# Will this change to a Trainium2 kernel pass its check?

The kernel runs 3 model parts in a row (unet, mamba780, pythia1b) on the 8 cores of one Trainium2 chip. It is written with Tile and Bass and kept as a source tree under src/, which a build step joins into one file. The check builds it, runs it in the instruction-level simulator with the race detector on, and compares the outputs with a reference. The source before the change passes.

## The change

~~~diff
--- a/src/mamba/config.py
+++ b/src/mamba/config.py
@@ -11,5 +11,5 @@
 }
 GA, TV, TP, PARAM_ROWS = 0, 12, 24, 32
 ORDER = (2, 0, 1)
-PG, Z, DT, U, WO, END = 32, 38, 44, 50, 56, 57
+PG, Z, DT, U, WO, END = 32, 38, 44, 51, 57, 58
 
--- a/src/mamba/weights.py
+++ b/src/mamba/weights.py
@@ -1,6 +1,6 @@
 from concourse import bass
 from src.common import stream
-from src.mamba.config import GA, PG, TP, TV
+from src.mamba.config import GA, PG, TP, TV, U
 def by_tiles(dst, src):
     head = src[0:1280].rearrange("(r x) c -> r x c", x=160)
     yield dst[:, 0:8], head[:, 0:128].rearrange("r x c -> x r c")
@@ -9,16 +9,19 @@
     yield dst[:, 10], src[1280:1408]
     yield dst[0:96, 11], src[1440:1536]
     yield dst[96:128, 11], src[1408:1440]
-def run(kit):
+def inputs(kit):
     m, ins, core = kit.m, kit.ins, kit.core["sync"]
-    u, at = ins["mamba780_w_u"], PG
+    at = PG
     for dst, src in (
-        (m["mpg"], u[:, 3072:3328]),
+        (m["mpg"], ins["mamba780_w_u"][:, 3072:3328]),
         (m["mz"][:, :, 0:384], ins["mamba780_w_z"]),
         (m["mz"][:, :, 384:390], ins["mamba780_w_dt"][:, bass.ds(core * 6, 6)]),
-        (m["mu"], u[:, bass.ds(core * 384, 384)]),
     ):
         at = stream.issue(kit, at, by_tiles(dst, src))
+    return at
+def rest(kit):
+    m, ins, core = kit.m, kit.ins, kit.core["sync"]
+    at = stream.issue(kit, U, by_tiles(m["mu"], ins["mamba780_w_u"][:, bass.ds(core * 384, 384)]))
     wo = ins["mamba780_w_o"].rearrange("(r p k) c -> p r (k c)", p=128, k=3)
     return stream.issue(kit, at, [(m["mwo"].rearrange("p (r k) c -> p r (k c)", k=3), wo)])
 PARAM_LOADS = 6 + 2 + 4
--- a/src/pythia/config.py
+++ b/src/pythia/config.py
@@ -17,5 +17,5 @@
 }
 PARAMS = (("g_a", 16), ("b_a", 16), ("g_m", 16), ("b_m", 16), ("b_o", 16), ("b_down", 16), ("b_up", 8))
 GA, BA, GM, BM, BO, BD, BU = 0, 16, 32, 48, 64, 80, 96
-K, V, QKV, UP, OUT, DOWN, END = 57, 58, 59, 62, 66, 67, 71
+K, V, QKV, UP, OUT, DOWN, END = 50, 58, 59, 62, 66, 67, 71
 
--- a/src/schedule.py
+++ b/src/schedule.py
@@ -19,9 +19,10 @@
     weights.projections(kit, "kq")
     stream.hold(kit, recv[2], 112)
     weights.projections(kit, "v")
-    at = mamba_weights.run(kit)
+    at = mamba_weights.inputs(kit)
+    pythia_weights.cache(kit, "pK", at)
     stream.hold(kit, recv[4], 16)
-    pythia_weights.cache(kit, "pK", at)
+    mamba_weights.rest(kit)
     stream.hold(kit, recv[5], 48)
     pythia_weights.cache(kit, "pV", V)
     pythia_weights.first(kit)
--- a/src/unet/conv.py
+++ b/src/unet/conv.py
@@ -9,18 +9,21 @@
 def bias(kit, out, row, cols, width, **flags):
     ones = kit.m["ones"][0 : row.shape[0], 0:1].to_broadcast([row.shape[0], width])
     return kit.nc.tensor.matmul(out, row[:, cols], ones, **flags)
-def part(kit, w, row, ps, lo, hi, tiles, residual, silu=None):
+def part(kit, w, row, ps, lo, hi, tiles, residual, silu=None, load=None):
     nc, m, s = kit.nc, kit.m, kit.s
     if tiles[0] == 0:
-        if silu is not None:
+        if load is not None:
             nc.tensor.wait_ge(s.act, silu + 1)
         bias(kit, ps, row, slice(0, 128), hi - lo, start=True, stop=False)
-    for t in tiles:
-        if silu is not None:
-            nc.tensor.wait_ge(s.act, silu + share.chunk(t))
-        for j, slot in enumerate(taps(t)):
-            stop = t == 9 and j == 2 and not residual
-            mm = nc.tensor.matmul(ps, w[:, slot, 0:128], m["hp"][:, t, 1 + lo + j : 1 + hi + j], start=False, stop=stop)
+    order = [(t, j) for t in tiles for j in range(3)] if load is None else [(t, j) for j in range(3) for t in tiles]
+    for t, j in order:
+        if load is not None:
+            if j == 0:
+                nc.tensor.wait_ge(s.act, silu + share.chunk(t))
+            if t == 0:
+                nc.tensor.wait_ge(s.ring[(load + 2 * j) % 8], 16 * ((load + 2 * j) // 8 + 1))
+        stop = (t, j) == (9, 2) and not residual
+        mm = nc.tensor.matmul(ps, w[:, taps(t)[j], 0:128], m["hp"][:, t, 1 + lo + j : 1 + hi + j], start=False, stop=stop)
     if residual and tiles[-1] == 9:
         for b in range(lo // 128, (hi + 127) // 128):
             a, z = max(lo, 128 * b), min(hi, 128 * b + 128)
@@ -50,9 +53,9 @@
     banks = [kit.ps[i] for i in BANKS[rnd - 1]]
     p0, p1, rem = banks[0][:, 0:cut], banks[2][:, 0 : 512 - cut], banks[3][0:32]
     pe.wait_ge(s.par[1], 112)
-    for i in range(6):
+    part(kit, w, row, p0, 0, cut, range(10), residual, n.act - 8, load).then_inc(s.pe)
+    for i in (1, 3, 5):
         pe.wait_ge(s.ring[(load + i) % 8], 16 * ((load + i) // 8 + 1))
-    part(kit, w, row, p0, 0, cut, range(10), residual, n.act - 8).then_inc(s.pe)
     rest(kit, w, banks[1], n.act - 4)
     part(kit, w, row, p1, cut, 512, range(4), residual)
     pe.wait_ge(s.dve, n.dve + 3)
--- a/src/unet/weights.py
+++ b/src/unet/weights.py
@@ -24,10 +24,10 @@
         loads.append((dst[:, 24 + 2 * j : 26 + 2 * j], rows[:, 128:160].rearrange("r (k t) c -> r k (t c)", t=2)))
     loads = [(d.rearrange("p t c -> p (t c)"), s) for d, s in loads]
     if at == C1:
-        at = stream.issue(kit, at, loads[:2])
+        at = stream.issue(kit, at, loads[:4])
         biases(kit)
         stream.hold(kit, kit.s.recv[0], 32)
-        loads = loads[2:]
+        loads = loads[4:]
     return stream.issue(kit, at, loads)
 def convs(kit):
     begin(kit)
~~~

## Review

The diff reorders the conv matmuls of the first part() call from tile-major to tap-major and waits on the ring for load+2*j per tap. Starting from the hunks in src/unet/conv.py: which weight slots does taps(t)[j] name for each j, and which semaphores guard them?

~~~text
$ cat -n src/unet/conv.py | sed -n '1,80p'
1	from src.common import exchange, groupnorm, groups
2	from src.common import pe as pe_warm
3	from src.unet import share
4	from src.unet.config import B2, B3, C1, C2, EPS, G2, G3
5	BANKS = ((5, 6, 7, 0, 1), (2, 3, 4, 5, 6))
6	IDLE = (2, 7)
7	def taps(t):
8	    return [8 * j + t if t < 8 else 16 + 2 * j + t for j in range(3)]
9	def bias(kit, out, row, cols, width, **flags):
10	    ones = kit.m["ones"][0 : row.shape[0], 0:1].to_broadcast([row.shape[0], width])
11	    return kit.nc.tensor.matmul(out, row[:, cols], ones, **flags)
12	def part(kit, w, row, ps, lo, hi, tiles, residual, silu=None):
13	    nc, m, s = kit.nc, kit.m, kit.s
14	    if tiles[0] == 0:
15	        if silu is not None:
16	            nc.tensor.wait_ge(s.act, silu + 1)
17	        bias(kit, ps, row, slice(0, 128), hi - lo, start=True, stop=False)
18	    for t in tiles:
19	        if silu is not None:
20	            nc.tensor.wait_ge(s.act, silu + share.chunk(t))
21	        for j, slot in enumerate(taps(t)):
22	            stop = t == 9 and j == 2 and not residual
23	            mm = nc.tensor.matmul(ps, w[:, slot, 0:128], m["hp"][:, t, 1 + lo + j : 1 + hi + j], start=False, stop=stop)
24	    if residual and tiles[-1] == 9:
25	        for b in range(lo // 128, (hi + 127) // 128):
26	            a, z = max(lo, 128 * b), min(hi, 128 * b + 128)
27	            mm = nc.tensor.matmul(ps[:, a - lo : z - lo], m["xo"][:, b, 0:128], m["identb"][:, a % 128 : a % 128 + z - a], start=False, stop=z == hi)
28	    return mm
29	def rest(kit, w, ps, silu):
30	    nc, m, s = kit.nc, kit.m, kit.s
31	    i = 0
32	    for t in range(10):
33	        nc.tensor.wait_ge(s.act, silu + share.chunk(t))
34	        for j, slot in enumerate(taps(t)):
35	            g = groups.group(i)
36	            mm = nc.tensor.matmul(ps[g], w[:, slot, 128:160], m["hp"][:, t, 1 + j : 513 + j], start=i < 4, stop=i >= 26)
37	            i += 1
38	    mm.then_inc(s.pe)
39	def total(kit, row, out, residual):
40	    nc, m, s = kit.nc, kit.m, kit.s
41	    nc.tensor.matmul(out, m["sel4"], m["rp"], start=True, stop=False)
42	    for b in range(4 if residual else 0):
43	        nc.tensor.matmul(out[:, 128 * b : 128 * b + 128], m["xo"][:, b, 128:160], m["identb"], start=False, stop=False)
44	    bias(kit, out, row, slice(128, 160), 512, start=False, stop=True).then_inc(s.pe)
45	def run(kit, n, rnd, name, load, residual):
46	    nc, m, s = kit.nc, kit.m, kit.s
47	    v, pe, a, g = nc.vector, nc.tensor, nc.scalar, nc.gpsimd
48	    w, row = m[name], m[name.replace("c", "crow")]
49	    (_, cut), _ = share.parts(rnd)
50	    banks = [kit.ps[i] for i in BANKS[rnd - 1]]
51	    p0, p1, rem = banks[0][:, 0:cut], banks[2][:, 0 : 512 - cut], banks[3][0:32]
52	    pe.wait_ge(s.par[1], 112)
53	    for i in range(6):
54	        pe.wait_ge(s.ring[(load + i) % 8], 16 * ((load + i) // 8 + 1))
55	    part(kit, w, row, p0, 0, cut, range(10), residual, n.act - 8).then_inc(s.pe)
56	    rest(kit, w, banks[1], n.act - 4)
57	    part(kit, w, row, p1, cut, 512, range(4), residual)
58	    pe.wait_ge(s.dve, n.dve + 3)
59	    total(kit, row, rem, residual)
60	    part(kit, w, row, p1, cut, 512, range(4, 10), residual).then_inc(s.pe)
61	    pe_warm.warm(kit, IDLE[rnd - 1], 4)
62	    v.wait_ge(s.sent, n.sent)
63	    v.wait_ge(s.pe, n.pe + 1)
64	    v.tensor_copy(m["hs"][:, 0:cut], p0).then_inc(s.dve)
65	    v.bn_stats(m["bn"][:, 0, 0:6], p0).then_inc(s.dve)
66	    v.wait_ge(s.pe, n.pe + 2)
67	    v.tensor_copy(m["rp"], banks[1]).then_inc(s.dve)
68	    v.wait_ge(s.pe, n.pe + 3)
69	    v.tensor_copy(m["hr"], rem).then_inc(s.dve)
70	    v.bn_stats(m["bn"][0:32, 1, 0:6], rem).then_inc(s.dve)
71	    at = groupnorm.moments(kit, n._replace(dve=n.dve + 5), 1, 1).dve
72	    g.wait_ge(s.credit[0], 16 * rnd)
73	    g.wait_ge(s.dve, n.dve + 1)
74	    share.main(kit, rnd, 0)
75	    g.wait_ge(s.dve, n.dve + 4)
76	    share.rem(kit, rnd, 0)
77	    share.rem(kit, rnd, 1)
78	    a.wait_ge(s.sent, n.sent)
79	    a.wait_ge(s.pe, n.pe + 4)
80	    a.copy(m["hs"][:, cut:512], p1).then_inc(s.act)
~~~

src/unet/conv.py line 8 puts tap j of tiles 0-7 in slots 8j+t and of tiles 8-9 in 24+2j and 25+2j; the reordered part() waits on load+2j alone, with loads 1, 3, 5 awaited after it. Following the src/unet/weights.py hunk: which load writes slots 24 to 29, and where do biases and the recv[0] hold stand?

~~~text
$ cat -n src/unet/weights.py | sed -n '1,45p'
1	from concourse import bass
2	from src.common import stream
3	from src.unet.config import C1, C2, HEAD_PARAMS, PARAMS, ROWS, WK, WQ, WV, X
4	def row(kit, name):
5	    vec = kit.ins["unet_" + name]
6	    return vec if len(vec.shape) == 2 else vec.unsqueeze(0)
7	def begin(kit):
8	    m = kit.m
9	    stream.issue(kit, X, [(m["xo"], kit.ins["unet_x"].rearrange("(b p) c -> p b c", p=128))])
10	    for i, name in enumerate(PARAMS):
11	        kit.nc.scalar.dma_start(out=m["urow"][i : i + 1], in_=row(kit, name)).then_inc(kit.s.par[0], 16)
12	def biases(kit):
13	    q, m = kit.nc.sync, kit.m
14	    for name, dst, i in ROWS:
15	        q.dma_start(out=m[dst][i : i + 1], in_=row(kit, name)).then_inc(kit.s.par[1], 16)
16	    for i, name in enumerate(HEAD_PARAMS):
17	        vec = kit.ins["unet_" + name].rearrange("(t k) -> t k", k=128)
18	        q.dma_start(out=m["hrow"][10 * i : 10 * i + 10], in_=vec).then_inc(kit.s.par[1], 16)
19	def conv(kit, name, at):
20	    dst, loads = kit.m[name], []
21	    for j in range(3):
22	        rows = kit.ins["unet_w_" + name][j].rearrange("(r x) c -> r x c", x=160)
23	        loads.append((dst[:, 8 * j : 8 * j + 8], rows[:, 0:128].rearrange("r (k t) c -> r k (t c)", t=8)))
24	        loads.append((dst[:, 24 + 2 * j : 26 + 2 * j], rows[:, 128:160].rearrange("r (k t) c -> r k (t c)", t=2)))
25	    loads = [(d.rearrange("p t c -> p (t c)"), s) for d, s in loads]
26	    if at == C1:
27	        at = stream.issue(kit, at, loads[:2])
28	        biases(kit)
29	        stream.hold(kit, kit.s.recv[0], 32)
30	        loads = loads[2:]
31	    return stream.issue(kit, at, loads)
32	def convs(kit):
33	    begin(kit)
34	    conv(kit, "c1", C1)
35	    for lane in range(3):
36	        stream.hold(kit, kit.s.recv[lane], 32)
37	    conv(kit, "c2", C2)
38	def heads(kit, name, at):
39	    core, loads = kit.core["sync"], []
40	    for lo, col in ((0, core * 128), (128, core // 4 * 128 + 1024)):
41	        dst = kit.m["w" + name][:, :, lo : lo + 128]
42	        rows = kit.ins["unet_w_" + name][:, bass.ds(col, 128)].rearrange("(r x) c -> r x c", x=160)
43	        loads.append((dst[:, 0:8], rows[:, 0:128].rearrange("r x c -> x r c")))
44	        loads += [(dst[:, 8 + a], rows[:, 128 + 16 * a : 144 + 16 * a]) for a in range(2)]
45	    return stream.issue(kit, at, loads)
~~~

src/unet/weights.py lines 21-24 show load 2j+1 alone writing slots 24+2j and 25+2j, which tiles 8 and 9 of tap j read; biases and the recv[0] hold follow loads[:2] (lines 27-29). Following stream.issue and stream.hold from there: what do ring numbers wait on, and where are ring and par used across src?

~~~text
$ grep -rnE 's\.ring|\bring\b|def issue|def hold|par\[1\]|stream\.(issue|hold)|recv\[' src
src/mamba/proj.py:10:        kit.nc.tensor.wait_ge(kit.s.ring[load % 8], 16 * (load // 8 + 1))
src/mamba/handover.py:10:        nc.tensor.wait_ge(s.recv[6], 48)
src/mamba/weights.py:21:        at = stream.issue(kit, at, by_tiles(dst, src))
src/mamba/weights.py:23:    return stream.issue(kit, at, [(m["mwo"].rearrange("p (r k) c -> p r (k c)", k=3), wo)])
src/mamba/out.py:12:    v.wait_ge(s.recv[LANE[b]], GATHERED[b])
src/mamba/out.py:19:    pe.wait_ge(s.recv[LANE[b]], GATHERED[b])
src/mamba/out.py:20:    pe.wait_ge(s.ring[WO % 8], 16 * (WO // 8 + 1))
src/mamba/prenorm.py:33:        engine.wait_ge(s.recv[5], 48)
src/pythia/norm.py:23:        engine.wait_ge(s.recv[5], 64)
src/pythia/final.py:18:    pe.wait_ge(s.recv[0], 128)
src/pythia/attn.py:11:        pe.wait_ge(s.ring[load % 8], 16 * (load // 8 + 1))
src/pythia/attn.py:101:    nc.tensor.wait_ge(s.ring[V % 8], 16 * (V // 8 + 1))
src/pythia/weights.py:5:    return stream.issue(kit, at, [(kit.m[name], src.rearrange("b one r e -> r (b one) e"))])
src/pythia/weights.py:9:    at = stream.issue(kit, QKV, loads)
src/pythia/weights.py:11:    return stream.issue(kit, at, [(m["pup"][:, 4 * i : 4 * i + 4], src[:, 4 * i : 4 * i + 4]) for i in range(4)])
src/pythia/weights.py:16:    return stream.issue(kit, at, [(m[name], src[name])])
src/pythia/ffn.py:9:        pe.wait_ge(s.ring[load % 8], 16 * (load // 8 + 1))
src/pythia/ffn.py:42:        pe.wait_ge(s.ring[load % 8], 16 * (load // 8 + 1))
src/pythia/ffn.py:50:    pe.wait_ge(s.ring[OUT % 8], 16 * (OUT // 8 + 1))
src/pythia/cache.py:5:    nc.tensor.wait_ge(s.ring[K % 8], 16 * (K // 8 + 1))
src/schedule.py:18:    stream.hold(kit, recv[2], 64)
src/schedule.py:20:    stream.hold(kit, recv[2], 112)
src/schedule.py:23:    stream.hold(kit, recv[4], 16)
src/schedule.py:25:    stream.hold(kit, recv[5], 48)
src/schedule.py:41:        g.wait_ge(s.recv[lane], count)
src/schedule.py:43:    g.wait_ge(s.recv[0], 128)
src/schedule.py:47:        g.wait_ge(s.ring[i], 16 * ((END - 1 - i) // 8 + 1))
src/schedule.py:58:        stream.hold(kit, s.pe, turned)
src/schedule.py:62:            stream.hold(kit, s.pe, n.pe - proj.PE_END + group)
src/schedule.py:68:        stream.hold(kit, s.pe, qkv.pe)
src/common/kit.py:19:        self.ring = [tc.alloc_semaphore(f"ring{i}") for i in range(RING)]
src/common/stream.py:2:def hold(kit, sem, value):
src/common/stream.py:4:def issue(kit, first, loads, engine=None):
src/common/stream.py:5:    q, ring = engine or kit.nc.sync, kit.s.ring
src/common/stream.py:9:            q.wait_ge(ring[i % RING], 16 * (i // RING))
src/common/stream.py:10:        q.dma_start(out=dst, in_=src).then_inc(ring[i % RING], 16)
src/common/exchange.py:4:    kit.nc.gpsimd.remote_dma_broadcast_einops(dst, src, remote_sem=kit.s.recv[lane], local_sem=kit.s.sent, repeat=pattern, sizes=sizes or None)
src/unet/intake.py:13:    nc.tensor.wait_ge(s.ring[X], 16)
src/unet/intake.py:47:    nc.tensor.wait_ge(s.par[1], 112)
src/unet/output.py:9:    pe.wait_ge(s.recv[2], 128)
(57 lines in all)
~~~

src/common/stream.py lines 9-10 make load i wait for ring i%8 at 16*(i//8), the end of load i-8, so load i-1 is not awaited there. From src/schedule.py lines 18-68 in that result: what stands ahead of each hold and load on the sync queue?

~~~text
$ cat -n src/schedule.py | sed -n '1,78p'
1	from src.common import consts, pe, stream
2	from src.common.kit import N
3	from src.mamba import block, handover, out, prenorm, proj
4	from src.mamba import plan as mamba_plan
5	from src.mamba import weights as mamba_weights
6	from src.pythia import block as pythia_block
7	from src.pythia import cache, norm
8	from src.pythia import plan as pythia_plan
9	from src.pythia import weights as pythia_weights
10	from src.pythia.config import END, OUT, V
11	from src.unet import attn, conv, intake, output, weights
12	from src.unet import plan as unet_plan
13	GRANTS = 8
14	ROWS = [*consts.ROWS, *unet_plan.ROWS, *mamba_plan.ROWS, *pythia_plan.ROWS]
15	def early_loads(kit):
16	    recv = kit.s.recv
17	    weights.convs(kit)
18	    stream.hold(kit, recv[2], 64)
19	    weights.projections(kit, "kq")
20	    stream.hold(kit, recv[2], 112)
21	    weights.projections(kit, "v")
22	    at = mamba_weights.run(kit)
23	    stream.hold(kit, recv[4], 16)
24	    pythia_weights.cache(kit, "pK", at)
25	    stream.hold(kit, recv[5], 48)
26	    pythia_weights.cache(kit, "pV", V)
27	    pythia_weights.first(kit)
28	def unet(kit, n):
29	    n = consts.build(kit, n)
30	    early_loads(kit)
31	    n = intake.run(kit, n)
32	    n = conv.first(kit, n, mamba_weights.params)
33	    n = conv.second(kit, n, pythia_weights.parameters)
34	    n = attn.run(kit, n)
35	    pe.warm(kit, 2, 16)
36	    n = output.run(kit, n)
37	    return cache.turn(kit, n, range(6), (2, 6))
38	def settle(kit, n):
39	    g, s = kit.nc.gpsimd, kit.s
40	    for lane, count in ((5, 64), (6, 64), (7, 16)):
41	        g.wait_ge(s.recv[lane], count)
42	        g.sem_inc(s.rows, 1)
43	    g.wait_ge(s.recv[0], 128)
44	    g.wait_ge(s.sent, n.sent)
45	    g.wait_ge(s.gone, 16 * GRANTS)
46	    for i in range(8):
47	        g.wait_ge(s.ring[i], 16 * ((END - 1 - i) // 8 + 1))
48	    g.sem_inc(s.settled, 1)
49	def run(kit):
50	    s, m, done = kit.s, kit.m, {}
51	    with kit.tc.tile_critical(name="all", done=done):
52	        n = unet(kit, N())
53	        turned = n.pe
54	        n = norm.setup(kit, n, 4)
55	        n = prenorm.setup(kit, n)
56	        pe.warm(kit, 1, 12)
57	        n = block.project(kit, n)
58	        stream.hold(kit, s.pe, turned)
59	        at = pythia_weights.rest(kit, "pwo", OUT)
60	        at = pythia_weights.rest(kit, "pdB", at)
61	        for name, group in (("pdA", 8), ("pdC", 17)):
62	            stream.hold(kit, s.pe, n.pe - proj.PE_END + group)
63	            at = pythia_weights.rest(kit, name, at)
64	        n = block.scan(kit, n)
65	        values = n.pool - 5
66	        rows = n
67	        n, qkv = pythia_block.project(kit, n)
68	        stream.hold(kit, s.pe, qkv.pe)
69	        pythia_weights.rest(kit, "pdD", at)
70	        n = pythia_block.attend(kit, n, qkv, values)
71	        settle(kit, n)
72	        done[s.act, rows.act] = [m["y0n"]]
73	        done[s.pool, rows.pool] = [m["y0n"]]
74	        done[s.act, n.act] = done[s.dve, n.dve] = [m["orow"]]
75	        done[s.pool, n.pool] = []
76	        for i, b in enumerate((2, 0, 1)):
77	            done[s.rows, i + 1] = [m[f"Z{b}"]]
78	        done[s.settled, 1] = [ap for name, ap in m.items() if name not in ("y0n", "orow", "Z0", "Z1", "Z2")] + kit.ps
~~~

src/schedule.py shows early_loads ahead of intake.run and conv.first, and pK (line 24) moving ahead of the recv[4] hold at 16 (line 23) with mu behind it. Hazards named: odd conv loads unawaited, pK overwriting a live tile, ring counts, recv[4] needing mu, c1 slots loaded before recv[0]. Following conv.first: which load reaches part()?

~~~text
$ cat -n src/unet/conv.py | sed -n '78,125p'
78	    a.wait_ge(s.sent, n.sent)
79	    a.wait_ge(s.pe, n.pe + 4)
80	    a.copy(m["hs"][:, cut:512], p1).then_inc(s.act)
81	    g.wait_ge(s.act, n.act + 1)
82	    share.main(kit, rnd, 1)
83	    v.wait_ge(s.act, n.act + 1)
84	    v.bn_stats(m["bn"][:, 0, 6:12], m["hs"][:, cut:512]).then_inc(s.dve)
85	    n = groupnorm.moments(kit, n._replace(pe=n.pe + 4, act=n.act + 1, dve=at + 1), 0, 2)
86	    gain, shift = ((G2, B2), (G3, B3))[rnd - 1]
87	    n = groupnorm.affine(kit, n, m["pc"][:, gain], m["pc"][:, shift], m["aff"][:, rnd], banks[4], EPS, IDLE[rnd - 1])
88	    pe_warm.warm(kit, IDLE[rnd - 1], 16)
89	    g.wait_ge(s.dve, n.dve)
90	    share.affine(kit, rnd)
91	    return n._replace(sent=n.sent + (144 if rnd == 2 else 96))
92	def first(kit, n, then):
93	    n = run(kit, n, 1, "c1", C1, False)
94	    then(kit)
95	    n = share.normalize(kit, n, 1)
96	    n = share.silu(kit, n, 1)
97	    kit.nc.gpsimd.wait_ge(kit.s.dve, n.dve)
98	    exchange.grant(kit, 0, [kit.m["G"]])
99	    return n
100	def second(kit, n, then):
101	    nc, m, s = kit.nc, kit.m, kit.s
102	    n = run(kit, n, 2, "c2", C2, True)
103	    (_, cut), _ = share.parts(2)
104	    banks = [kit.ps[i] for i in BANKS[1]]
105	    nc.scalar.wait_ge(s.dve, n.dve)
106	    for dst, ps in ((m["x2"][:, 0:cut], banks[0][:, 0:cut]), (m["x2"][:, cut:512], banks[2][:, 0 : 512 - cut]), (m["x2r"], banks[3][0:32])):
107	        nc.scalar.copy(dst, ps).then_inc(s.act)
108	    then(kit)
109	    return share.normalize(kit, n._replace(act=n.act + 3), 2)
~~~

conv.first passes C1 and conv.second C2 as load (lines 93 and 102); an act wait inside part() could stand in for an odd load if its writer had awaited one. The earlier list stopped before the rest of src/unet, so: which unet lines wait on ring, par or recv, and what are C1, C2 and X?

~~~text
$ grep -rnE 'ring\[|par\[|recv\[|\bC1\b|\bC2\b|stream\.|grant\(|RING|"(c1|c2|w)"' src/unet
src/unet/intake.py:13:    nc.tensor.wait_ge(s.ring[X], 16)
src/unet/intake.py:35:    nc.tensor.wait_ge(s.par[0], 16 * k)
src/unet/intake.py:47:    nc.tensor.wait_ge(s.par[1], 112)
src/unet/intake.py:74:    exchange.grant(kit, 0, [m["G"]])
src/unet/config.py:17:X, C1, C2, WK, WQ, WV, WO, END = 0, 1, 7, 13, 19, 25, 31, 32
src/unet/output.py:9:    pe.wait_ge(s.recv[2], 128)
src/unet/output.py:10:    pe.wait_ge(s.recv[3], 16)
src/unet/output.py:11:    pe.wait_ge(s.ring[WO % 8], 16 * (WO // 8 + 1))
src/unet/output.py:24:    pe.wait_ge(s.recv[4], 16)
src/unet/attn.py:19:            pe.wait_ge(s.ring[load % 8], 16 * (load // 8 + 1))
src/unet/attn.py:157:    exchange.grant(kit, 1, [m["Gm"]])
src/unet/attn.py:161:    exchange.grant(kit, 2, [m["G0"]])
src/unet/plan.py:5:    ("c1", 0, (128, 30, 160), BF16, U_IN, U_C1),
src/unet/plan.py:6:    ("c2", 9600, (128, 30, 160), BF16, U_IN, U_C2),
src/unet/conv.py:4:from src.unet.config import B2, B3, C1, C2, EPS, G2, G3
src/unet/conv.py:52:    pe.wait_ge(s.par[1], 112)
src/unet/conv.py:54:        pe.wait_ge(s.ring[(load + i) % 8], 16 * ((load + i) // 8 + 1))
src/unet/conv.py:93:    n = run(kit, n, 1, "c1", C1, False)
src/unet/conv.py:98:    exchange.grant(kit, 0, [kit.m["G"]])
src/unet/conv.py:102:    n = run(kit, n, 2, "c2", C2, True)
src/unet/weights.py:3:from src.unet.config import C1, C2, HEAD_PARAMS, PARAMS, ROWS, WK, WQ, WV, X
src/unet/weights.py:9:    stream.issue(kit, X, [(m["xo"], kit.ins["unet_x"].rearrange("(b p) c -> p b c", p=128))])
src/unet/weights.py:11:        kit.nc.scalar.dma_start(out=m["urow"][i : i + 1], in_=row(kit, name)).then_inc(kit.s.par[0], 16)
src/unet/weights.py:15:        q.dma_start(out=m[dst][i : i + 1], in_=row(kit, name)).then_inc(kit.s.par[1], 16)
src/unet/weights.py:18:        q.dma_start(out=m["hrow"][10 * i : 10 * i + 10], in_=vec).then_inc(kit.s.par[1], 16)
src/unet/weights.py:26:    if at == C1:
src/unet/weights.py:27:        at = stream.issue(kit, at, loads[:2])
src/unet/weights.py:29:        stream.hold(kit, kit.s.recv[0], 32)
src/unet/weights.py:31:    return stream.issue(kit, at, loads)
src/unet/weights.py:34:    conv(kit, "c1", C1)
src/unet/weights.py:36:        stream.hold(kit, kit.s.recv[lane], 32)
src/unet/weights.py:37:    conv(kit, "c2", C2)
src/unet/weights.py:41:        dst = kit.m["w" + name][:, :, lo : lo + 128]
src/unet/weights.py:45:    return stream.issue(kit, at, loads)
src/unet/weights.py:53:        stream.issue(kit, at, [(kit.m["wo"], src)])
src/unet/share.py:30:    v.wait_ge(s.recv[2], COUNT[rnd])
src/unet/share.py:32:        v.wait_ge(s.recv[i], COUNT[rnd])
~~~

From pK, mu, c1 and c2 in src/schedule.py, src/mamba/weights.py and src/unet: which lines of src allocate pK, mu, c1 and c2, and at what offsets?

~~~text
$ grep -rnE 'pK|\bmu\b|"c1"|"c2"|alloc_sbuf|offset|alias' src
src/mamba/proj.py:53:    tile(kit, 0, m["mu"], 0)
src/mamba/proj.py:60:    tile(kit, 1, m["mu"], 128)
src/mamba/proj.py:71:    tile(kit, 0, m["mu"], 256)
src/mamba/plan.py:8:    ("mu", 60608, (128, 12, 384), BF16, U_IN, M_PROJ),
src/mamba/weights.py:19:        (m["mu"], u[:, bass.ds(core * 384, 384)]),
src/pythia/plan.py:5:    ("pK", 86144, (128, 24, 256), BF16, U_IN, U_O),
src/pythia/weights.py:4:    src = kit.ins["pythia1b_" + {"pK": "k_past", "pV": "v_past"}[name]]
src/pythia/cache.py:14:            mm = nc.tensor.transpose(ps[:, 128 * k : 128 * k + 128], m["pK"][:, b, 128 * e : 128 * e + 128], m["identb"])
src/schedule.py:24:    pythia_weights.cache(kit, "pK", at)
src/common/arena.py:20:    nc.alloc_sbuf_tensor("arena", [128, TOTAL], mybir.dt.uint8)
src/common/arena.py:21:    return {n: nc.alloc_sbuf_tensor_at(n, list(s), d, offset=BASE + o)[:] for n, o, s, d, _, _ in rows}
src/unet/plan.py:5:    ("c1", 0, (128, 30, 160), BF16, U_IN, U_C1),
src/unet/plan.py:6:    ("c2", 9600, (128, 30, 160), BF16, U_IN, U_C2),
src/unet/conv.py:93:    n = run(kit, n, 1, "c1", C1, False)
src/unet/conv.py:102:    n = run(kit, n, 2, "c2", C2, True)
src/unet/weights.py:34:    conv(kit, "c1", C1)
src/unet/weights.py:37:    conv(kit, "c2", C2)
src/build.py:89:            self.edits.append((n.lineno, n.col_offset, n.end_col_offset, new))
src/build.py:95:                self.edit(n.lineno, n.col_offset, n.id, new)
src/build.py:103:                        self.edits.append((a.lineno, a.col_offset, a.end_col_offset, f"{a.name} as {self.prefix}{short}"))
src/build.py:105:                        self.edits.append((a.lineno, a.col_offset, a.end_col_offset, f"{a.name}, {short} as {self.prefix}{short}"))
src/build.py:108:            self.edits.append((n.lineno, n.col_offset, n.end_col_offset, "global " + ", ".join(self.prefix + x for x in n.names)))
src/build.py:112:            self.edit(n.lineno, line.index(n.name.encode(), line.index(b"class " if isinstance(n, ast.ClassDef) else b"def ", n.col_offset) + 4), n.name, self.prefix + n.name)
~~~

src/unet lines show ring waits of the conv only at src/unet/conv.py:54, C1=1 and C2=7; pK starts at 86144 (src/pythia/plan.py:5), mu at 60608 (src/mamba/plan.py:8), c1 at 0. Following those plan rows: which unet tiles lie under pK's 24*256*2 = 12288 bytes, with what start and end stages, and are c1's bytes shared early?

~~~text
$ cat -n src/unet/plan.py | sed -n '1,62p'
1	from src.common.arena import BF16, F32, U_AT, U_C1, U_C2, U_IN, U_O, U_QKV
2	D = 168064
3	E = D + 24576
4	ROWS = [
5	    ("c1", 0, (128, 30, 160), BF16, U_IN, U_C1),
6	    ("c2", 9600, (128, 30, 160), BF16, U_IN, U_C2),
7	    ("G", 19200, (128, 10, 512), BF16, U_IN, U_C2),
8	    ("wq", 30720, (128, 10, 256), BF16, U_IN, U_QKV),
9	    ("wk", 35840, (128, 10, 256), BF16, U_IN, U_QKV),
10	    ("wv", 40960, (128, 10, 256), BF16, U_IN, U_QKV),
11	    ("wo", 46080, (128, 10, 160), BF16, U_IN, U_O),
12	    ("xo", 49280, (128, 4, 160), BF16, U_IN, U_C2),
13	    ("hp", D, (128, 10, 516), BF16, U_IN, U_QKV),
14	    ("Gm", D + 10336, (128, 8, 640), BF16, U_QKV, U_O),
15	    ("hs", 29440, (128, 640), BF16, U_IN, U_O),
16	    ("hr", D + 21824, (32, 512), BF16, U_IN, U_O),
17	    ("hx", D + 22848, (128, 10, 128), BF16, U_QKV, U_QKV),
18	    ("x2", E + 864, (128, 512), F32, U_C2, U_O),
19	    ("x2r", E + 2912, (32, 512), F32, U_C2, U_O),
20	    ("rp", E + 4960, (128, 512), F32, U_C1, U_O),
21	    ("urow", E + 7008, (6, 160), BF16, U_IN, U_IN),
22	    ("crow1", E + 7328, (2, 160), BF16, U_IN, U_C1),
23	    ("crow2", E + 7648, (1, 160), BF16, U_IN, U_C2),
24	    ("urow_o", E + 7968, (1, 160), BF16, U_IN, U_O),
25	    ("hrow", E + 8288, (30, 128), BF16, U_IN, U_IN),
26	    ("pc", E + 8544, (128, 6, 2), F32, U_IN, U_C2),
27	    ("ph", E + 8608, (128, 30), F32, U_IN, U_IN),
28	    ("po", E + 8736, (128, 3, 2), F32, U_IN, U_AT),
29	    ("bn", E + 8768, (128, 2, 12), F32, U_IN, U_C2),
30	    ("mv", E + 8864, (128, 2, 3), F32, U_IN, U_C2),
31	    ("gs", E + 8896, (4, 4), F32, U_IN, U_C2),
32	    ("aff", E + 8928, (128, 3, 2, 2), F32, U_IN, U_C2),
33	    ("AF", E + 8992, (128, 3, 10, 2), F32, U_IN, U_QKV),
34	    ("q", 0, (128, 640), BF16, U_QKV, U_AT),
35	    ("km", 1280, (128, 2, 512), BF16, U_QKV, U_AT),
36	    ("va", 3328, (128, 4, 256), BF16, U_QKV, U_AT),
37	    ("p", 15360, (128, 10, 512), BF16, U_AT, U_AT),
38	    ("pT", 9472, (128, 4, 512), BF16, U_AT, U_AT),
39	    ("mixn", 13568, (128, 5, 128), BF16, U_AT, U_O),
40	    ("smax", 14848, (128, 40), F32, U_AT, U_AT),
41	]
~~~

src/unet/plan.py places unet rows below 50560 (xo ends at 49280+1280) or from 168064, so no unet row meets pK's 86144-98432 or mu's 60608-69824; c1's 0-9600 is shared only with rows from U_QKV or U_AT on. Following pK and mu further: do plan rows outside unet lie over those bytes during unet stages?

~~~text
$ grep -rnE '", ([5-9][0-9]{4}|1[0-9]{5}), \(' src
src/mamba/plan.py:7:    ("mz", 51200, (128, 12, 392), BF16, U_IN, M_PROJ),
src/mamba/plan.py:8:    ("mu", 60608, (128, 12, 384), BF16, U_IN, M_PROJ),
src/mamba/plan.py:10:    ("mwo", 76928, (128, 24, 192), BF16, U_IN, M_OUT),
src/mamba/plan.py:23:    ("gob", 50912, (128, 3), BF16, U_IN, P_AT),
src/mamba/plan.py:24:    ("mrows", 50560, (128, 128), BF16, U_IN, M_PRE),
src/mamba/plan.py:28:    ("dtb", 50816, (128, 6), BF16, U_IN, M_PROJ),
src/mamba/plan.py:29:    ("alog", 50848, (128, 6), BF16, U_IN, M_PROJ),
src/mamba/plan.py:30:    ("skp", 50880, (128, 6), BF16, U_IN, P_AT),
src/pythia/plan.py:5:    ("pK", 86144, (128, 24, 256), BF16, U_IN, U_O),
src/pythia/plan.py:6:    ("pV", 98432, (128, 24, 256), BF16, U_IN, P_AT),
src/pythia/plan.py:7:    ("pqkv", 110720, (128, 16, 768), BF16, U_IN, P_QKV),
src/pythia/plan.py:8:    ("pup", 135296, (128, 16, 1024), BF16, U_IN, P_FF),
src/pythia/plan.py:10:    ("pwo", 86144, (128, 2, 2048), BF16, M_SSD, P_FF),
src/pythia/plan.py:11:    ("pdB", 94336, (128, 1, 2048), BF16, M_SSD, P_FF),
src/pythia/plan.py:12:    ("pdA", 51200, (128, 2, 2048), BF16, M_SSD, P_FF),
src/pythia/plan.py:13:    ("pdC", 60608, (128, 2, 2048), BF16, M_SSD, P_FF),
src/pythia/plan.py:14:    ("pdD", 110720, (128, 3, 2048), BF16, P_AT, P_FF),
src/pythia/plan.py:20:    ("xs", 192704, (128, 12, 32), BF16, P_LN, P_END),
src/pythia/plan.py:21:    ("hA", 68800, (128, 16, 32), BF16, P_LN, P_QKV),
src/pythia/plan.py:22:    ("hM", 69824, (128, 16, 32), BF16, P_LN, P_FF),
src/pythia/plan.py:25:    ("qkvp", 199616, (128, 3, 256), BF16, P_QKV, P_QKV),
src/pythia/plan.py:26:    ("rt", 59392, (128, 4, 2, 32), F32, P_QKV, P_QKV),
src/pythia/plan.py:34:    ("sall", 70848, (32, 132), F32, P_AT, P_AT),
src/pythia/plan.py:35:    ("pr", 68800, (32, 132), F32, P_AT, P_AT),
src/pythia/plan.py:40:    ("part", 59392, (128, 16, 24), BF16, P_END, P_END),
~~~

The odd loads stand open: at src/unet/conv.py line 54 stands the printed wait that the change moves behind part(). Whether an unawaited DMA write and a matmul read are reported depends on the detector. From src/common/stream.py line 10 and dma_start: where is the race detector in lib/concourse?

~~~text
$ grep -rnE '[Rr]ace.?(detect|condition)|happens.before|vector.?clock|uninitialized' lib/concourse
(library or docs, not printed)
~~~

The rows printed have none starting in 86144-98432 before M_SSD but pV at 98432 and pK itself; 86144+12288 = 98432. Rows with symbolic offsets outside unet stay unseen. The library result names race_detector.pyi and timeline_sim.py among its files. Beside it: what do the docs say of DMA completion and of accesses that no wait orders?

~~~text
$ grep -rnE '[Rr]ace|in order|FIFO|out of order' docs
(library or docs, not printed)
~~~

Another hazard is recv[4], on which mu now waits (src/schedule.py line 23). From src/common/exchange.py line 4, where lane names recv: which lines of src send on lane 4, and do any stand behind the mamba projection that reads mu?

~~~text
$ grep -rnE 'exchange\.|LANE|lane|def broadcast|def send' src
src/mamba/proj.py:173:    exchange.grant(kit, 1, [kit.m["Y2"], kit.m["Y0"], kit.m["Y1"]])
src/mamba/proj.py:174:    exchange.grant(kit, 2, [kit.m["Z2"]])
src/mamba/block.py:21:    exchange.grant(kit, 3, [m["Z0"], m["Z1"]])
src/mamba/block.py:22:    exchange.grant(kit, 0, [m["GP"]])
src/mamba/ssd.py:6:LANE = {2: 3, 0: 4, 1: 2}
src/mamba/ssd.py:89:    exchange.send(kit, LANE[b], m[f"Y{b}"].bitcast(F32), ys[:, 0:386].bitcast(F32))
src/mamba/out.py:5:from src.mamba.ssd import LANE
src/mamba/out.py:7:ZLANE = {2: 5, 0: 6, 1: 7}
src/mamba/out.py:12:    v.wait_ge(s.recv[LANE[b]], GATHERED[b])
src/mamba/out.py:19:    pe.wait_ge(s.recv[LANE[b]], GATHERED[b])
src/mamba/out.py:32:    exchange.send(kit, ZLANE[b], m[f"Z{b}"], m["yo"][:, b])
src/pythia/final.py:5:def send(kit, n):
src/pythia/final.py:9:    exchange.send(kit, 0, m["GP"], m["part"].rearrange("p c t -> p (c t)"))
src/schedule.py:40:    for lane, count in ((5, 64), (6, 64), (7, 16)):
src/schedule.py:41:        g.wait_ge(s.recv[lane], count)
src/common/kit.py:8:LANES = 8
src/common/kit.py:21:        self.recv = [tc.alloc_semaphore(f"recv{i}", fresh=True) for i in range(LANES)]
src/common/exchange.py:3:def broadcast(kit, lane, dst, src, pattern, **sizes):
src/common/exchange.py:4:    kit.nc.gpsimd.remote_dma_broadcast_einops(dst, src, remote_sem=kit.s.recv[lane], local_sem=kit.s.sent, repeat=pattern, sizes=sizes or None)
src/common/exchange.py:5:def send(kit, lane, dst, src):
src/common/exchange.py:6:    broadcast(kit, lane, dst, src, "R p c -> S p R c")
src/common/exchange.py:7:def send_rem(kit, lane, dst, src):
src/common/exchange.py:9:        broadcast(kit, lane, dst[:, 8 + a], src[16 * a : 16 * a + 16], "R p c -> S (R p) c")
src/common/exchange.py:10:def send_woven(kit, lane, dst, src):
src/common/exchange.py:11:    broadcast(kit, lane, dst, src, "R (k t) c -> S (R k) t c", k=16)
src/unet/intake.py:74:    exchange.grant(kit, 0, [m["G"]])
src/unet/output.py:42:    for lane, lo, hi, first in ((5, 0, 384, 1), (6, 384, 512, 3)):
src/unet/output.py:44:        exchange.send(kit, lane, m["G0"][:, 0:8, lo:hi], m["hs"][:, lo:hi])
src/unet/output.py:46:        exchange.send_rem(kit, lane, m["G0"][:, :, lo:hi], m["hr"][:, lo:hi])
src/unet/attn.py:157:    exchange.grant(kit, 1, [m["Gm"]])
src/unet/attn.py:161:    exchange.grant(kit, 2, [m["G0"]])
src/unet/attn.py:163:    for lane, (b, lo, hi) in enumerate(((1, 0, 256), (3, 256, 512), (4, 512, 640)), 2):
src/unet/attn.py:165:        exchange.send(kit, lane, m["Gm"][:, :, lo:hi], m["hs"][:, lo:hi])
src/unet/conv.py:98:    exchange.grant(kit, 0, [kit.m["G"]])
src/unet/weights.py:35:    for lane in range(3):
src/unet/weights.py:36:        stream.hold(kit, kit.s.recv[lane], 32)
src/unet/share.py:10:def send_main(kit, rnd, lane, dst, src):
src/unet/share.py:11:    (exchange.send_woven if rnd < 2 else exchange.send)(kit, lane, dst[:, 0:8], src)
src/unet/share.py:12:def send_rem(kit, rnd, lane, dst, src):
src/unet/share.py:14:        exchange.send_woven(kit, lane, dst[:, 8:10], src)
(41 lines in all)
~~~

The src result shows recv[4]'s unet sender at src/unet/attn.py:163-165 (lane 4), ahead of mamba in src/schedule.py lines 34-57; src/mamba/ssd.py also sends on lane 4. The docs result did not show DMA completion order or detector rules. The open odd-load hazard weighs most: will the check report matmul reads of slots 24-29 as unordered with their loads?

## Verdict

1. The change makes the first part() call tap-major, waits on load+2j only, and moves the waits for loads 1, 3, 5 behind it. It also issues four c1 loads before recv[0], moves pK ahead of recv[4] and mu behind it.
2. src/unet/conv.py:8 puts tiles 8-9 of tap j in slots 24+2j and 25+2j. src/unet/weights.py:23-24 writes tiles 0-7 with load 2j and those two slots with load 2j+1. Before, lines 53-54 awaited all six loads. Now the matmul at tile 8 reads slot 24+2j with load+2j+1 unawaited.
3. Substitutes: src/common/stream.py:9 makes load i await load i-8, not i-1. With C1=1, load 6 (slots 28-29) follows load 5, the last one awaited inside part(); par[1] at 112 comes from DMAs issued ahead of it. The unet grep shows no act-side ring wait. The hazard should fire in c1, and likely in c2.
4. pK: 86144+12288=98432; printed rows show no overlap before M_SSD (pwo, pdB). Rows with symbolic offsets outside unet were not seen: open, light.
5. Ring counts: PG 32, Z 38, DT 44, K 50, U 51, WO 57, V 58 are contiguous.
6. recv[4]: src/unet/attn.py:163-165 sends before mamba reads mu; a deadlock is unlikely.
7. Step 3 weighs most. Detector and DMA-order rules were not read; a data race is the likely report, a bad read the alternative.

Forecast: data race.

## The check

~~~text
tile_stack_unet_mamba780_pythia1b.py: 40 modules, 1897 lines
E   concourse.bass_interp.WorkerRaceCondition: Worker process crashed during simulation: 1 (exit code 1), 2 (exit code 1), 3 (exit code 1), 4 (exit code 1), 6 (exit code 1), 7 (exit code 1), 8 (exit code 1)
E   Worker 1 raised bass_rust.RaceCondition: Single-core race (core 0)
E   READ(timed_kernel/c1_106) without proper synchronization with prior op WRITE(timed_kernel/c1_106) that updates ring6 to 16, but this READ only waited on ring6 >= 0. The prior op is SDMA packets on HWDGE queue of SP (qSPDynamicHW) engines 0,1,2,3,4,5,6,7 (#13 on engine 0).
E   Prior Instruction I-292 :  SP DMACopy out=[dt.bfloat16@timed_kernel/c1_106_set+4480:[[4800, 128], [1, 1], [1, 320]]] in=[dt.bfloat16@unet_w_c1_set+430080:[[25600, 8], [320, 16], [1, 320]]] queue=qSPDynamicHW mode=Copy oob_is_err=True cce_op=AluOpType.bypass single_packet=False ant_dge_precooked=False  update:S[ring6]+=16 layer=timed_kernel
E   Current Instruction I-604 :  PE Matmult out=[dt.float32@bank5_set:[[512, 128], [1, 254]]] in=[dt.bfloat16@timed_kernel/hp_114_set+4131:[[5160, 128], [1, 254]], dt.bfloat16@timed_kernel/c1_106_set+4480:[[4800, 128], [1, 128]]] start_tensor_calc=False stop_tensor_calc=False tile_size=(128, 128) tile_position=(0, 0)  layer=timed_kernel
E   Prior WRITE AP: PhysicalAccessPattern(ap=[[4800, 128], [1, 1], [1, 320]], offset=4480, dtype=dt.bfloat16, dynamic_ap_info=None, memref='timed_kernel/c1_106', memsetref='timed_kernel/c1_106_set', shape_register=None, bass_ap=None)
E   Current READ AP: PhysicalAccessPattern(ap=[[4800, 128], [1, 128]], offset=4480, dtype=dt.bfloat16, dynamic_ap_info=None, memref='timed_kernel/c1_106', memsetref='timed_kernel/c1_106_set', shape_register=None, bass_ap=None)
E   Shadow view of prior WRITE:164
E   Shadow view of current READ:303
E   Prior Instruction Traceback:
E     File "test_sim_stack_unet_mamba780_pythia1b.py", line 1161, in test_tile_stack_unet_mamba780_pythia1b
E       _rtest()
E     File "test_sim_stack_unet_mamba780_pythia1b.py", line 867, in test_tile_stack_unet_mamba780_pythia1b
E       _ret = tile_stack_unet_mamba780_pythia1b_kernel(tc, ins, outs)
E     File "src/main.py:10, in tile_stack_unet_mamba780_pythia1b_kernel
E       schedule__run(kit)
E     File "src/schedule.py:53, in schedule__run
E       n = schedule__unet(kit, common_kit__N())
E     File "src/schedule.py:31, in schedule__unet
E       schedule__early_loads(kit)
E     File "src/schedule.py:17, in schedule__early_loads
E       unet_weights__convs(kit)
E     File "src/unet/weights.py:34, in unet_weights__convs
E       unet_weights__conv(kit, "c1", unet_config__C1)
E     File "src/unet/weights.py:31, in unet_weights__conv
E       return common_stream__issue(kit, at, loads)
E     File "src/common/stream.py:10, in common_stream__issue
E       q.dma_start(out=dst, in_=src).then_inc(ring[i % common_kit__RING], 16)
E   Current Instruction Traceback:
E     File "test_sim_stack_unet_mamba780_pythia1b.py", line 1161, in test_tile_stack_unet_mamba780_pythia1b
E       _rtest()
E     File "test_sim_stack_unet_mamba780_pythia1b.py", line 867, in test_tile_stack_unet_mamba780_pythia1b
E       _ret = tile_stack_unet_mamba780_pythia1b_kernel(tc, ins, outs)
E     File "src/main.py:10, in tile_stack_unet_mamba780_pythia1b_kernel
E       schedule__run(kit)
E     File "src/schedule.py:53, in schedule__run
E       n = schedule__unet(kit, common_kit__N())
E     File "src/schedule.py:33, in schedule__unet
E       n = unet_conv__first(kit, n, mamba_weights__params)
E     File "src/unet/conv.py:96, in unet_conv__first
...
E     File "src/unet/conv.py:26, in unet_conv__part
E       mm = nc.tensor.matmul(ps, w[:, unet_conv__taps(t)[j], 0:128], m["hp"][:, t, 1 + lo + j : 1 + hi + j], start=False, stop=stop)
E   caused by RuntimeError: in instruction I-604: OpDebugInfo(OpDebugInfoData { op_name: None, tensorizer_id: None, filename: Some("tile_stack_unet_mamba780_pythia1b.py"), lineno: Some(1496), bass_funcname: Some("unet_conv__part"), kernel_name: Some("test_tile_stack_unet_mamba780_pythia1b:timed_kernel"), 
E   (The other workers' errors are in this exception's `raised`, and on stderr.)
1 failed
~~~

## Finding the cause

The run reported the read of c1 slot 28 (offset 4480 = 28*160) by part() without waiting ring6 to 16, which is load 6, as traced. From src/mamba/proj.py:10 in the earlier ring list: which loads do the projection waits name now that U moved to 51 and K to 50?

~~~text
$ grep -rnE '\b(PG|Z|DT|U|WO|K|V|QKV|END)\b' src
src/mamba/proj.py:4:from src.mamba.config import DT, PG, U, Z
src/mamba/proj.py:37:    weights(kit, PG)
src/mamba/proj.py:42:    weights(kit, Z)
src/mamba/proj.py:43:    weights(kit, DT)
src/mamba/proj.py:52:    weights(kit, U)
src/mamba/config.py:14:PG, Z, DT, U, WO, END = 32, 38, 44, 51, 57, 58
src/mamba/plan.py:4:V = 69824
src/mamba/plan.py:9:    ("mpg", V, (128, 12, 256), BF16, U_IN, M_PROJ),
src/mamba/plan.py:49:    ("vde", V, (128, 2, 384), BF16, M_SSD, M_SSD),
src/mamba/plan.py:50:    ("pn", V + 1536, (128, 2, 128), BF16, M_SSD, M_SSD),
src/mamba/plan.py:51:    ("gT", V + 2048, (128, 3, 128), BF16, M_SSD, P_AT),
src/mamba/plan.py:52:    ("H", V + 2816, (128, 2, 384), BF16, M_SSD, P_AT),
src/mamba/plan.py:53:    ("ys", V + 4352, (128, 3, 400), BF16, M_SSD, P_AT),
src/mamba/weights.py:3:from src.mamba.config import GA, PG, TP, TV, U
src/mamba/weights.py:14:    at = PG
src/mamba/weights.py:24:    at = stream.issue(kit, U, by_tiles(m["mu"], ins["mamba780_w_u"][:, bass.ds(core * 384, 384)]))
src/mamba/out.py:4:from src.mamba.config import COLS, EPS, WO
src/mamba/out.py:20:    pe.wait_ge(s.ring[WO % 8], 16 * (WO // 8 + 1))
src/mamba/out.py:32:    exchange.send(kit, ZLANE[b], m[f"Z{b}"], m["yo"][:, b])
src/mamba/out.py:35:    kit.nc.sync.dma_start(out=kit.outs[1][128 * b : 128 * b + 128], in_=kit.m[f"Z{b}"].rearrange("p r c -> p (r c)"))
src/pythia/config.py:20:K, V, QKV, UP, OUT, DOWN, END = 50, 58, 59, 62, 66, 67, 71
src/pythia/attn.py:4:from src.pythia.config import FIRST, QKV, V
src/pythia/attn.py:10:    for load in range(QKV, QKV + 3):
src/pythia/attn.py:101:    nc.tensor.wait_ge(s.ring[V % 8], 16 * (V // 8 + 1))
src/pythia/weights.py:2:from src.pythia.config import PARAMS, QKV
src/pythia/weights.py:9:    at = stream.issue(kit, QKV, loads)
src/pythia/cache.py:1:from src.pythia.config import K
src/pythia/cache.py:5:    nc.tensor.wait_ge(s.ring[K % 8], 16 * (K // 8 + 1))
src/schedule.py:10:from src.pythia.config import END, OUT, V
src/schedule.py:27:    pythia_weights.cache(kit, "pV", V)
src/schedule.py:48:        g.wait_ge(s.ring[i], 16 * ((END - 1 - i) // 8 + 1))
src/schedule.py:78:            done[s.rows, i + 1] = [m[f"Z{b}"]]
src/unet/config.py:17:X, C1, C2, WK, WQ, WV, WO, END = 0, 1, 7, 13, 19, 25, 31, 32
src/unet/output.py:4:from src.unet.config import WO
src/unet/output.py:11:    pe.wait_ge(s.ring[WO % 8], 16 * (WO // 8 + 1))
~~~

The part() loop needs a wait on the odd load at tile 8, and that wait may fall between act waits. From the diff hunk of src/unet/conv.py: what are the exact lines of part() and run() in the tree as it stands now?

~~~text
$ cat -n src/unet/conv.py | sed -n '7,66p'
7	def taps(t):
8	    return [8 * j + t if t < 8 else 16 + 2 * j + t for j in range(3)]
9	def bias(kit, out, row, cols, width, **flags):
10	    ones = kit.m["ones"][0 : row.shape[0], 0:1].to_broadcast([row.shape[0], width])
11	    return kit.nc.tensor.matmul(out, row[:, cols], ones, **flags)
12	def part(kit, w, row, ps, lo, hi, tiles, residual, silu=None, load=None):
13	    nc, m, s = kit.nc, kit.m, kit.s
14	    if tiles[0] == 0:
15	        if load is not None:
16	            nc.tensor.wait_ge(s.act, silu + 1)
17	        bias(kit, ps, row, slice(0, 128), hi - lo, start=True, stop=False)
18	    order = [(t, j) for t in tiles for j in range(3)] if load is None else [(t, j) for j in range(3) for t in tiles]
19	    for t, j in order:
20	        if load is not None:
21	            if j == 0:
22	                nc.tensor.wait_ge(s.act, silu + share.chunk(t))
23	            if t == 0:
24	                nc.tensor.wait_ge(s.ring[(load + 2 * j) % 8], 16 * ((load + 2 * j) // 8 + 1))
25	        stop = (t, j) == (9, 2) and not residual
26	        mm = nc.tensor.matmul(ps, w[:, taps(t)[j], 0:128], m["hp"][:, t, 1 + lo + j : 1 + hi + j], start=False, stop=stop)
27	    if residual and tiles[-1] == 9:
28	        for b in range(lo // 128, (hi + 127) // 128):
29	            a, z = max(lo, 128 * b), min(hi, 128 * b + 128)
30	            mm = nc.tensor.matmul(ps[:, a - lo : z - lo], m["xo"][:, b, 0:128], m["identb"][:, a % 128 : a % 128 + z - a], start=False, stop=z == hi)
31	    return mm
32	def rest(kit, w, ps, silu):
33	    nc, m, s = kit.nc, kit.m, kit.s
34	    i = 0
35	    for t in range(10):
36	        nc.tensor.wait_ge(s.act, silu + share.chunk(t))
37	        for j, slot in enumerate(taps(t)):
38	            g = groups.group(i)
39	            mm = nc.tensor.matmul(ps[g], w[:, slot, 128:160], m["hp"][:, t, 1 + j : 513 + j], start=i < 4, stop=i >= 26)
40	            i += 1
41	    mm.then_inc(s.pe)
42	def total(kit, row, out, residual):
43	    nc, m, s = kit.nc, kit.m, kit.s
44	    nc.tensor.matmul(out, m["sel4"], m["rp"], start=True, stop=False)
45	    for b in range(4 if residual else 0):
46	        nc.tensor.matmul(out[:, 128 * b : 128 * b + 128], m["xo"][:, b, 128:160], m["identb"], start=False, stop=False)
47	    bias(kit, out, row, slice(128, 160), 512, start=False, stop=True).then_inc(s.pe)
48	def run(kit, n, rnd, name, load, residual):
49	    nc, m, s = kit.nc, kit.m, kit.s
50	    v, pe, a, g = nc.vector, nc.tensor, nc.scalar, nc.gpsimd
51	    w, row = m[name], m[name.replace("c", "crow")]
52	    (_, cut), _ = share.parts(rnd)
53	    banks = [kit.ps[i] for i in BANKS[rnd - 1]]
54	    p0, p1, rem = banks[0][:, 0:cut], banks[2][:, 0 : 512 - cut], banks[3][0:32]
55	    pe.wait_ge(s.par[1], 112)
56	    part(kit, w, row, p0, 0, cut, range(10), residual, n.act - 8, load).then_inc(s.pe)
57	    for i in (1, 3, 5):
58	        pe.wait_ge(s.ring[(load + i) % 8], 16 * ((load + i) // 8 + 1))
59	    rest(kit, w, banks[1], n.act - 4)
60	    part(kit, w, row, p1, cut, 512, range(4), residual)
61	    pe.wait_ge(s.dve, n.dve + 3)
62	    total(kit, row, rem, residual)
63	    part(kit, w, row, p1, cut, 512, range(4, 10), residual).then_inc(s.pe)
64	    pe_warm.warm(kit, IDLE[rnd - 1], 4)
65	    v.wait_ge(s.sent, n.sent)
66	    v.wait_ge(s.pe, n.pe + 1)
~~~

One hazard stayed open: plan rows with symbolic offsets under pK's 86144-98432. From ROWS in src/schedule.py line 14, which joins consts, unet, mamba and pythia: which rows have symbolic offsets, and what do their base names equal?

~~~text
$ grep -rnE '^    \("[A-Za-z0-9_]+", [A-Z]|^[A-Z][A-Z_, ]* = |^    \(f|^ROWS|TOTAL' src
src/mamba/proj.py:5:PE_END, ACT_END, DVE_END, POOL_END = 22, 26, 32, 3
src/mamba/proj.py:6:Z_PE, Z_ACT, Z_DVE = {2: 4, 0: 6, 1: 8}, {2: 3, 0: 5, 1: 6}, {2: 2, 0: 4, 1: 5}
src/mamba/proj.py:7:Z_BANK = {2: 2, 0: 3, 1: 4}
src/mamba/config.py:1:EPS = 1e-05
src/mamba/config.py:2:COLS = 192
src/mamba/config.py:3:SPEC = ("core_a", "core_b", "hbm")
src/mamba/config.py:4:SHARDS = {
src/mamba/config.py:12:GA, TV, TP, PARAM_ROWS = 0, 12, 24, 32
src/mamba/config.py:13:ORDER = (2, 0, 1)
src/mamba/config.py:14:PG, Z, DT, U, WO, END = 32, 38, 44, 51, 57, 58
src/mamba/plan.py:2:D = 168064
src/mamba/plan.py:3:S = 5120
src/mamba/plan.py:4:V = 69824
src/mamba/plan.py:5:C = 209312
src/mamba/plan.py:6:ROWS = [
src/mamba/plan.py:9:    ("mpg", V, (128, 12, 256), BF16, U_IN, M_PROJ),
src/mamba/plan.py:12:    ("y0n", D, (128, 4, 1536), BF16, M_SSD, P_END),
src/mamba/plan.py:13:    ("xg", D + 12288, (128, 12, 384), BF16, M_PRE, M_PROJ),
src/mamba/plan.py:14:    ("up", D + 21504, (128, 5, 388), BF16, M_PROJ, M_PROJ),
src/mamba/plan.py:15:    ("uS", D + 25408, (128, 5, 384), BF16, M_PROJ, P_AT),
src/mamba/plan.py:16:    ("sz", D + 29248, (128, 3, 384), BF16, M_PROJ, P_AT),
src/mamba/plan.py:17:    ("rbc", D + 31552, (128, 384), F32, M_PRE, M_PROJ),
src/mamba/plan.py:18:    ("t1", D + 33088, (128, 384), F32, M_SSD, P_AT),
src/mamba/plan.py:19:    ("yb", D + 34624, (128, 384), BF16, M_SSD, P_AT),
src/mamba/plan.py:21:    ("dup", D, (128, 384), BF16, M_PRE, M_PRE),
src/mamba/plan.py:25:    ("pm", S, (128, 36), F32, M_PRE, P_AT),
src/mamba/plan.py:26:    ("rst", S + 160, (128, 3), F32, M_PRE, M_PROJ),
src/mamba/plan.py:27:    ("mrs", S + 192, (128, 3, 2), F32, M_OUT, P_AT),
src/mamba/plan.py:31:    ("aneg", S + 320, (128, 6), F32, M_PRE, M_PROJ),
src/mamba/plan.py:32:    ("wts", S + 352, (128, 10), BF16, M_PRE, M_PRE),
src/mamba/plan.py:33:    ("dx", S + 384, (128, 3, 6), F32, M_PROJ, M_PROJ),
src/mamba/plan.py:34:    ("dl", S + 480, (128, 3, 6), F32, M_PROJ, M_PROJ),
src/mamba/plan.py:35:    ("dt", S + 576, (128, 3, 6), F32, M_PROJ, P_AT),
src/mamba/plan.py:36:    ("dA", S + 672, (128, 3, 6), F32, M_PROJ, M_SSD),
src/mamba/plan.py:37:    ("lr", S + 768, (128, 3, 6), F32, M_PROJ, M_SSD),
src/mamba/plan.py:38:    ("nlr", S + 864, (128, 3, 6), F32, M_PROJ, P_AT),
src/mamba/plan.py:39:    ("elr", S + 960, (128, 3, 6), F32, M_PROJ, P_AT),
src/mamba/plan.py:40:    ("dte", S + 1056, (128, 3, 6), F32, M_PROJ, M_SSD),
src/mamba/plan.py:41:    ("ec", S + 1152, (128, 3, 6), F32, M_PROJ, P_AT),
src/mamba/plan.py:42:    ("dAb", C, (128, 2, 18), BF16, M_PROJ, P_AT),
(154 lines in all)
~~~

The run reports the PE read of c1 slot 28 unordered with load 6 on ring6. The last lines show U=51 in src/mamba/config.py:14, K=50 in src/pythia/config.py:20, and part() has its ring waits at t == 0 alone; the symbolic-row list stopped at 40 of 154 lines. Does a wait on the odd load at tile 8 clear the report?

The message names a PE Matmult in part() that reads c1 at offset 4480 = 28*160, slot 28, with ring6 only waited to 0, against the DMA that raises ring6 to 16. Slot 28 is tile 8 of tap 2 (src/unet/conv.py:8: 16+2*2+8). src/unet/weights.py:24 writes it with load 2*2+1 of c1, so load C1+5 = 6, ring 6. The change moved the waits for load+1, load+3 and load+5 behind the first part() (lines 56-58) and put inside it the wait on load+2*j at t == 0 (lines 23-24). That covers tiles 0-7 of each tap and leaves tiles 8 and 9 without the load that fills them. The same gap stands for c2, where conv.second passes load C2.

~~~diff
--- a/src/unet/conv.py
+++ b/src/unet/conv.py
@@ -20,8 +20,9 @@
         if load is not None:
             if j == 0:
                 nc.tensor.wait_ge(s.act, silu + share.chunk(t))
-            if t == 0:
-                nc.tensor.wait_ge(s.ring[(load + 2 * j) % 8], 16 * ((load + 2 * j) // 8 + 1))
+            if t in (0, 8):
+                i = load + 2 * j + t // 8
+                nc.tensor.wait_ge(s.ring[i % 8], 16 * (i // 8 + 1))
         stop = (t, j) == (9, 2) and not residual
         mm = nc.tensor.matmul(ps, w[:, taps(t)[j], 0:128], m["hp"][:, t, 1 + lo + j : 1 + hi + j], start=False, stop=stop)
     if residual and tiles[-1] == 9:
~~~

The race on c1 likely disappears, and c2 is covered by the same wait. The tap-major start, early c1 loads and early pK load all remain. The check likely passes; the rows with symbolic offsets under pK that were not listed remain the main doubt.

~~~text
tile_stack_unet_mamba780_pythia1b.py: 40 modules, 1898 lines
Relative error of output 0 in the simulator: 3.721e-03
Relative error of output 1 in the simulator: 5.279e-03
Relative error of output 2 in the simulator: 6.104e-03
1 passed
~~~

## Why

In src/unet/conv.py the change made the first part() call tap-major, with one ring wait per tap inside it, on load + 2*j at t == 0; the waits on load+1, load+3 and load+5 followed the call. Slot 28 of c1, read at tile 8 of tap 2, is written by load 6 (C1+5), which raises ring6. The run raised RaceCondition on that read, with ring6 waited only to 0. The one edit added the odd load's wait at tile 8, and the check passed. The runs do not isolate c2. Before the change and in the version that passed, PE's ring6 wait for load 6 stood ahead of its first read of slot 28; in the version that failed, behind it.

Read before the verdict: src/unet/conv.py:1-80, src/unet/weights.py:1-45, src/schedule.py:1-78, src/unet/conv.py:78-125, src/unet/plan.py:1-62.
